# Will this change to a Trainium2 kernel pass its check?

The kernel runs 3 model parts in a row (unet, mamba780, pythia1b) on the 8 cores of one Trainium2 chip. It is written with Tile and Bass and kept as a source tree under src/, which a build step joins into one file. The check builds it, runs it in the instruction-level simulator with the race detector on, and compares the outputs with a reference. The source before the change passes.

## The change

~~~diff
--- a/src/mamba/rows.py
+++ b/src/mamba/rows.py
@@ -19,8 +19,8 @@
         freed.append(s.act.up(A.copy(out=part[:, 2 * n : 2 * n + 2, i, :], in_=bank[:, 0:384].rearrange("p (s c) -> p s c", c=GROUP))))
         s.act.owns(bank)
         s.pe.owns(bank)
-    s.pe.owns(yg, wo)
-    s.act.owns(part)
+    s.pe.done(yg, wo)
+    s.act.done(part)
 def finish(k, pid):
     nc, a = k.nc, k.arena
     V, tot, total, y1s = nc.vector, a["ma.tot"], a["ma.sum"], a["ma.y1s"]
--- a/src/pythia/load.py
+++ b/src/pythia/load.py
@@ -13,16 +13,16 @@
 def cache(k, ins):
     v = k.arena["py.v"]
     k.stream.load("py.v", [(v, v[:, :, :], ins["pythia1b_v_past"][:, 0, :, :].rearrange("b s e -> s b e"))])
-def attention(k, ins):
+def attention(k, ins, names):
     a = k.arena
     tiles = lambda n: ins["pythia1b_" + n][:, :].rearrange("(t p) n -> p t n", p=128)
-    k.stream.load("py.w", [(a[f"py.{n}"], a[f"py.{n}"][:, :, :], tiles(m)) for n, m in (("wq", "w_q"), ("wk", "w_k"), ("wv", "w_v"), ("wo", "w_o"))])
+    for n in names:
+        w = a["py." + n.replace("_", "")]
+        k.stream.load("py." + n, [(w, w[:, :, :], tiles(n))])
 def up(k, ins):
     w = k.arena["py.wup"]
     k.stream.load("py.wup", [(w, w[:, :, :], ins["pythia1b_w_up"][:, :].rearrange("(t p) n -> p t n", p=128))])
-def down(k, ins):
-    rows = ins["pythia1b_w_down"][:, :].rearrange("(t p) n -> p t n", p=128)
-    for i, part in enumerate((slice(0, EARLY), slice(EARLY, UP))):
-        w = k.arena[f"py.wdown{i}"]
-        k.stream.load("py.wdown", [(w, w[:, :, :], rows[:, part, :])])
+def down(k, ins, part):
+    w, rows = k.arena[f"py.wdown{part}"], ins["pythia1b_w_down"][:, :].rearrange("(t p) n -> p t n", p=128)
+    k.stream.load("py.wdown", [(w, w[:, :, :], rows[:, slice(EARLY, UP) if part else slice(0, EARLY), :])])
 
--- a/src/schedule.py
+++ b/src/schedule.py
@@ -45,6 +45,7 @@
     pythia_load.keys(k, ins)
     unet_load.output(k, ins)
     mamba_load.steps(k, ins)
+    pythia_load.cache(k, ins)
     unet_setup.columns(k)
     unet_setup.spread(k, 6, 3, 4)
     mamba_setup.vectors(k, 6)
@@ -55,25 +56,27 @@
     gate(a["un.H0b1"])
     mamba_load.inputs(k, ins)
     mamba_load.outputs(k, ins)
+    pythia_load.attention(k, ins, ("w_v", "w_o"))
     unet.attention(k)
     warm(k, "warm4", 12)
     unet.finish(k)
     pythia_setup.turn_keys(k, 0, 6)
     warm(k, "warm5", 16)
     gate(a["y0.3"])
-    pythia_load.attention(k, ins)
-    pythia_load.cache(k, ins)
+    pythia_load.attention(k, ins, ("w_q", "w_k"))
     pythia_load.up(k, ins)
     mamba.enter(k)
     unet.store(k, outs)
     mamba.body(k)
-    pythia_load.down(k, ins)
+    pythia_load.down(k, ins, 0)
     mamba.share(k)
+    gate(a["ma.pays"])
+    pythia_load.down(k, ins, 1)
     mamba.reduce(k)
     pythia.enter(k, lambda s, part: busy(k, s, (3, 8)[part]))
     pythia.project(k)
+    pythia.attention(k)
     mamba.rows_out(k)
-    pythia.attention(k)
     tc.no_sync_barrier()
     pythia.outputs(k)
     warm(k, "warm6", 18)
--- a/src/unet/attend.py
+++ b/src/unet/attend.py
@@ -1,22 +1,29 @@
 from concourse import mybir
 from src.common.tables import EXP, preload
+from src.unet import qkv
 ALU = mybir.AluOpType
 ACT = mybir.ActivationFunctionType
-UNITS = ((0, 0), (1, 0), (0, 1), (1, 1), (2, 0), (2, 1), (0, 2), (1, 2), (0, 3), (1, 3))
+UNITS = ((0, 0), (1, 0), (0, 1), (1, 1), (0, 2), (1, 2), (2, 0), (2, 1), (0, 3), (1, 3))
 SCORE, TURN, OUT, MIX = (0, 1, 2), (3, 4), (5, 6), 7
 N = len(UNITS)
-def run(k):
+def run(k, H):
     nc, a = k.nc, k.arena
     T, A, V, bank, ident = nc.tensor, nc.scalar, nc.vector, a.bank, a["ident"]
     kT, qT, kq3, q3, v = (a["un." + n] for n in ("kT", "qT", "kq3", "q3", "v"))
     p, pT, mix, total, nmax = (a["un." + n] for n in ("p", "pT", "mix", "sum", "nmax"))
     with k.sections.open("un.attend") as s:
         preload(k, EXP)
+        ready = qkv.run(k, s, H)
+        s.act.hold(T, ready["qT"])
+        s.dve.hold(T, ready["kT"])
         scored, highest, raised, turned, copied, mixed, scaled = ([0] * N for _ in range(7))
         def score(u):
             h, i = UNITS[u]
             if u >= 3:
                 s.act.hold(T, raised[u - 3])
+            if h == 2:
+                s.aux.hold(T)
+                s.act.hold(T, ready["third"])
             q, key = (q3[:, 128 * i : 128 * i + 128], kq3[0:64, :]) if h == 2 else (qT[64 * h : 64 * h + 64, 128 * i : 128 * i + 128], kT[64 * h : 64 * h + 64, :])
             scored[u] = s.pe.up(T.matmul(bank[SCORE[u % 3]][:, :], lhsT=q, rhs=key, start=True, stop=True))
         def soften(u):
@@ -61,7 +68,7 @@
             s.dve.up(V.tensor_copy(out=out[:, :], in_=half[0:n, 0 : 128 * len(tiles)]))
             s.dve.done(out)
         pair, third = slice(0, 128), slice(128, 192)
-        after = {3: (a["un.mixsa"], pair, (0, 1)), 5: (a["un.mixs3"], third, (0, 1)), 7: (a["un.mixsb"], pair, (2,)), 9: (a["un.mixsc"], pair, (3,))}
+        after = {3: (a["un.mixsa"], pair, (0, 1)), 5: (a["un.mixsb"], pair, (2,)), 7: (a["un.mixs3"], third, (0, 1)), 9: (a["un.mixsc"], pair, (3,))}
         for u in (0, 1):
             score(u)
             soften(u)
@@ -76,5 +83,8 @@
                 if u - 1 in after:
                     send(*after[u - 1])
         s.pe.owns(kT, qT, kq3, q3, v, ident)
-        s.all_own(p, pT, mix, total, nmax, *bank)
+        s.act.owns(qT, kq3)
+        s.dve.owns(kT, v)
+        for c in (s.pe, s.act, s.dve):
+            c.owns(p, pT, mix, total, nmax, *bank)
 
--- a/src/unet/layer.py
+++ b/src/unet/layer.py
@@ -1,6 +1,5 @@
-import concourse.bass as bass
 from src.common.exchange import gather
-from src.unet import attend, conv, norm, out, qkv
+from src.unet import attend, conv, norm, out
 CHANNELS = "R (p a) c -> S (R p) a c"
 def spread(k, n, m):
     a = k.arena
@@ -20,12 +19,10 @@
     spread(k, 0, 0)
 def attention(k):
     a, tc = k.arena, k.tc
-    qkv.run(k, both(k, 0))
-    k.nc.scalar.dma_start(out=a["un.q3"][:, :], in_=a["un.kq3"][64:128, bass.ds(k.apid % 2 * 256, 256)])
-    attend.run(k)
+    attend.run(k, both(k, 0))
     third, slots = a["un.mixall3"][:, :, :].rearrange("p g (h n) -> p (g h) n", h=2), "R p n -> S p R n"
     pair = lambda t: (a[f"un.mixall{t}"][:, :, :], a[f"un.mixs{t}"][:, :], slots, None)
-    gather(tc, pair("a"), (third, a["un.mixs3"][:, :], slots, None), pair("b"), pair("c"))
+    gather(tc, pair("a"), pair("b"), (third, a["un.mixs3"][:, :], slots, None), pair("c"))
 def finish(k):
     a = k.arena
     out.run(k)
--- a/src/unet/qkv.py
+++ b/src/unet/qkv.py
@@ -1,44 +1,46 @@
+import concourse.bass as bass
 from concourse import mybir
 from src.unet.config import EOF_SCALE, ROW
 ALU = mybir.AluOpType
 ACT = mybir.ActivationFunctionType
-def run(k, H):
+def run(k, s, H):
     nc, a = k.nc, k.arena
-    T, bank = nc.tensor, a.bank
-    kT, qT, kq3, v, col = a["un.kT"], a["un.qT"], a["un.kq3"], a["un.v"], a["un.colf"]
-    with k.sections.open("un.qkv") as s:
-        made = [0] * 7
-        for side in (0, 1):
-            for b, w in enumerate((a["un.w3"], a["un.wk"], a["un.wq"])):
-                out = bank[b][:, 256 * side : 256 * side + 256]
-                for t in range(ROW):
-                    ins = T.matmul(out, lhsT=w[:, t, :], rhs=H[side][t % 2][:, t // 2, 1:257], start=t == 0, stop=t == ROW - 1)
-                if side:
-                    made[b] = s.pe.up(ins)
-                    s.pe.owns(w)
-            for i in (2 * side, 2 * side + 1):
-                acc = bank[3 + i][:, 0:192]
-                for t in range(ROW):
-                    at = 1 + 128 * (i % 2)
-                    ins = T.matmul(acc, lhsT=H[side][t % 2][:, t // 2, at : at + 128], rhs=a["un.wv"][:, t, :], start=t == 0, stop=t == ROW - 1)
-                made[3 + i] = s.pe.up(ins)
-        A, V = nc.scalar, nc.vector
-        def values(i):
-            s.pe.hold(V, made[3 + i])
-            s.dve.up(V.tensor_tensor(out=v[:, i, :], in0=bank[3 + i][:, 0:192], in1=a["un.bvb"][:, :], op=ALU.add))
-        values(0)
-        values(1)
-        s.pe.hold(A, made[0])
-        s.act.up(A.activation(out=kq3[64:128, :], in_=bank[0][64:128, :], func=ACT.Identity, bias=col[64:128, 2:3], scale=EOF_SCALE))
-        s.act.up(A.activation(out=kq3[0:64, :], in_=bank[0][0:64, :], func=ACT.Identity, bias=col[0:64, 2:3], scale=1.0))
-        s.act.done(kq3)
-        s.pe.hold(A, made[1])
-        s.act.up(A.activation(out=kT[:, :], in_=bank[1][:, :], func=ACT.Identity, bias=col[:, 0:1], scale=1.0))
-        s.pe.hold(A, made[2])
-        s.act.up(A.activation(out=qT[:, :], in_=bank[2][:, :], func=ACT.Identity, bias=col[:, 1:2], scale=EOF_SCALE))
-        values(2)
-        values(3)
-        s.pe.owns(*H[0], *H[1], a["un.wv"], *bank[0:7])
-        s.act.owns(kT, qT, col, *bank[0:3])
-        s.dve.owns(v, a["un.bvb"], *bank[3:7])
+    T, bank, A, V = nc.tensor, a.bank, nc.scalar, nc.vector
+    kT, qT, kq3, q3, v, col = a["un.kT"], a["un.qT"], a["un.kq3"], a["un.q3"], a["un.v"], a["un.colf"]
+    made = [0] * 7
+    for side in (0, 1):
+        for b, w in enumerate((a["un.w3"], a["un.wk"], a["un.wq"])):
+            out = bank[b][:, 256 * side : 256 * side + 256]
+            for t in range(ROW):
+                ins = T.matmul(out, lhsT=w[:, t, :], rhs=H[side][t % 2][:, t // 2, 1:257], start=t == 0, stop=t == ROW - 1)
+            if side:
+                made[b] = s.pe.up(ins)
+                s.pe.owns(w)
+        for i in (2 * side, 2 * side + 1):
+            acc = bank[3 + i][:, 0:192]
+            for t in range(ROW):
+                at = 1 + 128 * (i % 2)
+                ins = T.matmul(acc, lhsT=H[side][t % 2][:, t // 2, at : at + 128], rhs=a["un.wv"][:, t, :], start=t == 0, stop=t == ROW - 1)
+            made[3 + i] = s.pe.up(ins)
+    def values(i):
+        s.pe.hold(V, made[3 + i])
+        return s.dve.up(V.tensor_tensor(out=v[:, i, :], in0=bank[3 + i][:, 0:192], in1=a["un.bvb"][:, :], op=ALU.add))
+    values(0)
+    values(1)
+    s.pe.hold(A, made[0])
+    s.act.up(A.activation(out=kq3[64:128, :], in_=bank[0][64:128, :], func=ACT.Identity, bias=col[64:128, 2:3], scale=EOF_SCALE))
+    s.act.chain(A)
+    s.aux.up(A.dma_start(out=q3[:, :], in_=kq3[64:128, bass.ds(k.apid % 2 * 256, 256)]), 16)
+    s.pe.hold(V, made[1])
+    s.dve.up(V.tensor_scalar(out=kT[:, :], in0=bank[1][:, :], scalar1=col[:, 0:1], scalar2=None, op0=ALU.add))
+    s.pe.hold(A, made[2])
+    n = s.act.up(A.activation(out=qT[:, :], in_=bank[2][:, :], func=ACT.Identity, bias=col[:, 1:2], scale=EOF_SCALE))
+    third = s.act.up(A.activation(out=kq3[0:64, :], in_=bank[0][0:64, :], func=ACT.Identity, bias=col[0:64, 2:3], scale=1.0))
+    values(2)
+    m = values(3)
+    s.pe.owns(*H[0], *H[1], a["un.wv"])
+    s.act.owns(col)
+    s.aux.owns(kq3, q3)
+    s.dve.owns(a["un.bvb"], col)
+    return {"qT": n, "kT": m, "third": third}
 
~~~

## Review

The change moves weight loads, merges the unet.qkv section into unet.attend and switches owns to done in mamba/rows.py. This look is to find where sections, their channels and the methods owns, done, hold, up, chain and all_own are defined.

~~~text
$ grep -rnE 'def (owns|done|hold|up|chain|all_own|open|load|gate|gather|busy|warm)\b|\baux\b|class ' src
src/mamba/mix.py:29:def gate(k, s, m, gated):
src/pythia/load.py:20:def up(k, ins):
src/common/warm.py:1:def warm(k, name, count, bank=7):
src/common/warm.py:4:def busy(k, s, count, bank=7):
src/common/kit.py:5:class Kit:
src/common/arena.py:26:class Arena:
src/common/stream.py:3:class Stream:
src/common/stream.py:14:    def load(self, name, rows):
src/common/order.py:3:LINES = ("pe", "act", "dve", "pool", "aux")
src/common/order.py:6:class Count:
src/common/order.py:9:    def up(self, ins, by=1):
src/common/order.py:13:    def hold(self, engine, n=None):
src/common/order.py:17:    def owns(self, *tensors):
src/common/order.py:19:    def done(self, *tensors):
src/common/order.py:21:    def chain(self, engine):
src/common/order.py:23:class Section:
src/common/order.py:27:        self.pe, self.act, self.dve, self.pool, self.aux = counts
src/common/order.py:29:    def all_own(self, *tensors):
src/common/order.py:30:        for c in (self.pe, self.act, self.dve, self.pool, self.aux):
src/common/order.py:33:class Sections:
src/common/order.py:38:    def open(self, name):
src/common/exchange.py:4:def gather(tc, *parts, stream=None):
src/build.py:43:class Module:
src/build.py:112:            self.edit(n.lineno, line.index(n.name.encode(), line.index(b"class " if isinstance(n, ast.ClassDef) else b"def ", n.col_offset) + 4), n.name, self.prefix + n.name)
src/build.py:158:def load(name):
~~~

The last look placed Count, Section and Sections in src/common/order.py, with owns at line 17, done at 19 and chain at 21. This look is to find what owns and done tell Tile, and what the aux line and section exit do.

~~~text
$ cat -n src/common/order.py | sed -n '1,70p'
1	from contextlib import contextmanager
2	SETS = 6
3	LINES = ("pe", "act", "dve", "pool", "aux")
4	def views(tensors):
5	    return [t[:] for t in {t.name: t for t in tensors}.values()]
6	class Count:
7	    def __init__(self, tc, name):
8	        self.sem, self.n, self.tensors, self.early = tc.alloc_semaphore(name), 0, [], {}
9	    def up(self, ins, by=1):
10	        ins.then_inc(self.sem, by)
11	        self.n += by
12	        return self.n
13	    def hold(self, engine, n=None):
14	        n = self.n if n is None else n
15	        if n > 0:
16	            engine.wait_ge(self.sem, n)
17	    def owns(self, *tensors):
18	        self.tensors += tensors
19	    def done(self, *tensors):
20	        self.early.setdefault(self.n, []).extend(tensors)
21	    def chain(self, engine):
22	        self.hold(engine)
23	class Section:
24	    def __init__(self, counts):
25	        for c in counts:
26	            c.n, c.tensors, c.early = 0, [], {}
27	        self.pe, self.act, self.dve, self.pool, self.aux = counts
28	        self.rows, self.values, self.sums = [], [], []
29	    def all_own(self, *tensors):
30	        for c in (self.pe, self.act, self.dve, self.pool, self.aux):
31	            if c.n:
32	                c.owns(*tensors)
33	class Sections:
34	    def __init__(self, tc):
35	        self.tc, self.turn = tc, 0
36	        self.sets = [[Count(tc, f"{line}{i}") for line in LINES] for i in range(SETS)]
37	    @contextmanager
38	    def open(self, name):
39	        counts = self.sets[self.turn % SETS]
40	        self.turn += 1
41	        done, s = {}, Section(counts)
42	        with self.tc.tile_critical(name=name, done=done):
43	            yield s
44	            for c in counts:
45	                for n, tensors in sorted({**c.early, **({c.n: c.early.get(c.n, []) + c.tensors} if c.n else {})}.items()):
46	                    done[(c.sem, n)] = views(tensors)
~~~

The last look showed owns releasing at a line's final count and done at the count of that moment, from six rotating count sets. This look is to find in src/mamba/rows.py which counts still rise after the changed done lines, and who writes part.

~~~text
$ cat -n src/mamba/rows.py | sed -n '1,62p'
1	import concourse.bass as bass
2	from concourse import mybir
3	from src.mamba.config import GROUP, VAL
4	ALU = mybir.AluOpType
5	BANKS = (1, 2, 5, 6)
6	RING = len(BANKS)
7	def partial(k, s, first, last):
8	    nc, a = k.nc, k.arena
9	    T, A, yg, wo, part = nc.tensor, nc.scalar, a["ma.yg"], a["ma.wo"], a["ma.part"]
10	    freed = s.rows
11	    for n in range(first, last):
12	        at, (i, n) = len(freed), divmod(n, 4)
13	        bank = a.bank[BANKS[at % RING]]
14	        if at >= RING:
15	            s.act.hold(T, freed[at - RING])
16	        for m in range(VAL):
17	            ins = T.matmul(bank[:, 0:384], lhsT=yg[:, m, 128 * i : 128 * i + 128], rhs=wo[:, m, 384 * n : 384 * n + 384], start=m == 0, stop=m == VAL - 1)
18	        s.pe.hold(A, s.pe.up(ins))
19	        freed.append(s.act.up(A.copy(out=part[:, 2 * n : 2 * n + 2, i, :], in_=bank[:, 0:384].rearrange("p (s c) -> p s c", c=GROUP))))
20	        s.act.owns(bank)
21	        s.pe.owns(bank)
22	    s.pe.owns(yg, wo)
23	    s.act.owns(part)
24	def finish(k, pid):
25	    nc, a = k.nc, k.arena
26	    V, tot, total, y1s = nc.vector, a["ma.tot"], a["ma.sum"], a["ma.y1s"]
27	    with k.sections.open("ma.y1") as s:
28	        for i in range(3):
29	            y0 = a[f"y0.{i}"]
30	            s.dve.up(V.scalar_tensor_tensor(
31	                out=y1s[:, i, :], in0=total[:, i, :], scalar=tot[:, 24 + i : 25 + i], in1=y0[:, bass.ds(pid * GROUP, GROUP)], op0=ALU.mult, op1=ALU.add))
32	            s.dve.owns(y0)
33	        s.dve.owns(tot, total, y1s)
~~~

The shift of semaphore sets and the new order of sections depend on src/schedule.py. This look is to find the order of all sections and loads, the gate helper, and which sections run before and after pythia.attention and mamba.rows_out.

~~~text
$ cat -n src/schedule.py | sed -n '1,80p'
1	from src.common import consts
2	from src.common.kit import Kit
3	from src.common.warm import busy, warm
4	from src.mamba import layer as mamba
5	from src.mamba import load as mamba_load
6	from src.mamba import plan as mamba_plan
7	from src.mamba import setup as mamba_setup
8	from src.pythia import layer as pythia
9	from src.pythia import load as pythia_load
10	from src.pythia import plan as pythia_plan
11	from src.pythia import setup as pythia_setup
12	from src.unet import layer as unet
13	from src.unet import load as unet_load
14	from src.unet import plan as unet_plan
15	from src.unet import setup as unet_setup
16	def place(a):
17	    unet_plan.place(a)
18	    mamba_plan.weights(a)
19	    mamba_plan.place(a)
20	    pythia_plan.weights(a)
21	    pythia_plan.place(a)
22	def run(tc, ins, outs):
23	    k = Kit(tc)
24	    a, gate = k.arena, k.stream.after
25	    place(a)
26	    unet_load.first(k, ins)
27	    unet_load.conv(k, ins, "un.w1", "unet_w_c1")
28	    unet_load.conv(k, ins, "un.w2", "unet_w_c2")
29	    consts.build(k)
30	    unet_setup.pads(k)
31	    pythia_setup.blank(k)
32	    unet_load.vectors(k, ins)
33	    unet_load.columns(k, ins)
34	    mamba_load.vectors(k, ins)
35	    unet.enter(k)
36	    pythia_load.vectors(k, ins)
37	    gate(a["un.H0b1"])
38	    unet_load.queries(k, ins)
39	    unet_load.values(k, ins)
40	    consts.scan(k)
41	    unet_setup.spread(k, 7, 0, 3)
42	    warm(k, "warm1", 12)
43	    unet.conv1(k)
44	    gate(a["un.H1b1"])
45	    pythia_load.keys(k, ins)
46	    unet_load.output(k, ins)
47	    mamba_load.steps(k, ins)
48	    unet_setup.columns(k)
49	    unet_setup.spread(k, 6, 3, 4)
50	    mamba_setup.vectors(k, 6)
51	    warm(k, "warm2", 6)
52	    unet.conv2(k)
53	    pythia_setup.vectors(k, 6)
54	    warm(k, "warm3", 8)
55	    gate(a["un.H0b1"])
56	    mamba_load.inputs(k, ins)
57	    mamba_load.outputs(k, ins)
58	    unet.attention(k)
59	    warm(k, "warm4", 12)
60	    unet.finish(k)
61	    pythia_setup.turn_keys(k, 0, 6)
62	    warm(k, "warm5", 16)
63	    gate(a["y0.3"])
64	    pythia_load.attention(k, ins)
65	    pythia_load.cache(k, ins)
66	    pythia_load.up(k, ins)
67	    mamba.enter(k)
68	    unet.store(k, outs)
69	    mamba.body(k)
70	    pythia_load.down(k, ins)
71	    mamba.share(k)
72	    mamba.reduce(k)
73	    pythia.enter(k, lambda s, part: busy(k, s, (3, 8)[part]))
74	    pythia.project(k)
75	    mamba.rows_out(k)
76	    pythia.attention(k)
77	    tc.no_sync_barrier()
78	    pythia.outputs(k)
79	    warm(k, "warm6", 18)
80	    mamba.store(k, outs)
~~~

The last reads showed that partial takes a range and, before the change, releases yg, wo and part through owns, and that rows_out stood before attention; the diff puts done in place of owns and attention before rows_out. This look is to find every site of partial, ma.yg, ma.part, ma.pays and the moved pythia tiles.

~~~text
$ grep -rnE 'partial\(|ma\.(yg|part|pays)"|rows_out|py\.v"|py\.w|un\.kq3|un\.q3|un\.mixall3|"q3"|sections\.open|\bapid\b|def place|def weights' src
src/mamba/tail.py:12:def partial(k):
src/mamba/tail.py:14:    T, V, y2, yg, wo, ones, pay = nc.tensor, nc.vector, a["ma.y2"], a["ma.yg"], a["ma.wo"], a["ones"], a["ma.pay"]
src/mamba/tail.py:16:    with k.sections.open("ma.partial") as s:
src/mamba/tail.py:33:    T, V, pays, tot, xp, res = nc.tensor, nc.vector, a["ma.pays"], a["ma.tot"], a["xp"], a["ma.res"]
src/mamba/tail.py:35:    with k.sections.open("ma.finish") as s:
src/mamba/layer.py:12:    tail.partial(k)
src/mamba/layer.py:14:    gather(k.tc, (a["ma.pays"][:, :, :].bitcast(words), a["ma.pay"][:, :].bitcast(words), "R p n -> S p R n", None))
src/mamba/layer.py:16:    tail.finish(k, lambda s: rows.partial(k, s, 0, 12))
src/mamba/layer.py:19:    part, total = a["ma.part"][:, :, :, :].rearrange("p s i c -> p (s i c)"), a["ma.sum"][:, :, :].rearrange("p i c -> p (i c)")
src/mamba/layer.py:21:def rows_out(k):
src/mamba/project.py:13:    with k.sections.open("ma.project") as s:
src/mamba/setup.py:10:    with k.sections.open("ma.heads") as s:
src/mamba/setup.py:27:    with k.sections.open("ma.blank") as s:
src/mamba/rows.py:7:def partial(k, s, first, last):
src/mamba/rows.py:9:    T, A, yg, wo, part = nc.tensor, nc.scalar, a["ma.yg"], a["ma.wo"], a["ma.part"]
src/mamba/rows.py:27:    with k.sections.open("ma.y1") as s:
src/mamba/plan.py:7:def weights(a):
src/mamba/plan.py:14:def place(a):
src/mamba/plan.py:18:    at = a.pack("u", at, ("ma.fade", [128, 6, 768], BF16), ("ma.y", [128, VAL, POS], BF16), ("ma.y2", [128, VAL, POS], BF16), ("ma.yg", [128, VAL, POS], BF16))
src/mamba/plan.py:25:    at = a.pack("u", 32768, ("ma.part", [128, 8, 3, 192], BF16), ("ma.sum", [128, 3, 192], BF16), ("ma.y1s", [128, 3, 192], BF16))
src/mamba/plan.py:26:    at = a.pack("u", at, ("ma.pay", [128, 342], BF16), ("ma.pays", [128, 8, 342], BF16))
src/mamba/prep.py:13:    with k.sections.open("ma.prep") as s:
src/mamba/prep.py:61:    with k.sections.open("ma.wrap") as s:
src/pythia/norm.py:15:    with k.sections.open("py.norm") as s:
src/pythia/norm.py:52:    with k.sections.open("py.residual") as s:
src/pythia/mlp.py:10:    T, A, V, w, hm, pre, hid = nc.tensor, nc.scalar, nc.vector, a["py.wup"], a["py.hm"], a["py.pre"], a["py.hid"]
src/pythia/mlp.py:29:    T, V, mix, hid, wo, wd, part = nc.tensor, nc.vector, a["py.mix"], a["py.hid"], a["py.wo"], [a["py.wdown0"], a["py.wdown1"]], a["py.part"]
src/pythia/mlp.py:31:    with k.sections.open("py.outputs") as s:
src/pythia/setup.py:8:    with k.sections.open("py.blank") as s:
src/pythia/setup.py:18:    with k.sections.open("py.rope") as s:
src/pythia/setup.py:32:    with k.sections.open(f"py.keys{first}") as s:
src/pythia/plan.py:11:def weights(a):
src/pythia/plan.py:12:    a.pack("w3", 0, *((f"py.{n}", [128, IN, HEAD], BF16) for n in ("wq", "wk", "wv")), ("py.wo", [128, PART, 2048], BF16))
src/pythia/plan.py:13:    a.pack("kv", 0, ("py.keys", [128, PART, B, PAST], BF16), ("py.v", [128, B, HEAD], BF16))
src/pythia/plan.py:15:    a.pack("u", 0, ("py.wup", [128, IN, 1024], BF16))
src/pythia/plan.py:16:    a.pack("w1", 0, ("py.wdown0", [128, EARLY, 2048], BF16), ("py.wdown1", [128, UP - EARLY, 2048], BF16))
src/pythia/plan.py:21:def place(a):
src/pythia/finish.py:8:    with k.sections.open("py.finish") as s:
src/pythia/attend.py:10:    q, key, keys, v = a["py.q"], a["py.k"], a["py.keys"], a["py.v"]
src/pythia/attend.py:13:    with k.sections.open("py.attend") as s:
(76 lines in all)
~~~

This look is to find in src/common/stream.py how loads queue, which engine issues them, and what gate, named after in that class, waits for.

~~~text
$ cat -n src/common/stream.py | sed -n '1,45p'
1	from src.common.order import views
2	RING = 8
3	class Stream:
4	    def __init__(self, tc):
5	        self.tc, self.nc, self.turn, self.gate = tc, tc.nc, 0, None
6	        self.ring = [tc.alloc_semaphore(f"load{i}") for i in range(RING)]
7	    def after(self, tensor):
8	        self.gate = tensor
9	    def _begin(self):
10	        if self.gate is not None:
11	            self.nc.sync.keepalive_nop([self.nc.sync.lower_ap(self.gate[:])])
12	        self.gate = None
13	        return self.nc.sync
14	    def load(self, name, rows):
15	        for tensor, view, src in rows:
16	            sem = self.ring[self.turn % RING]
17	            self.turn += 1
18	            done = {(sem, 16): [tensor[:]] + ([self.gate[:]] if self.gate is not None else [])}
19	            with self.tc.tile_critical(name=f"{name}{self.turn}", done=done):
20	                self._begin().dma_start(out=view, in_=src).then_inc(sem, 16)
21	    def group(self, name, rows, queue=None):
22	        sem = self.ring[self.turn % RING]
23	        self.turn += 1
24	        tensors = [r[0] for r in rows] + ([self.gate] if queue is None and self.gate is not None else [])
25	        with self.tc.tile_critical(name=name, done={(sem, 16 * len(rows)): views(tensors)}):
26	            q = queue or self._begin()
27	            for _, view, src in rows:
28	                q.dma_start(out=view, in_=src).then_inc(sem, 16)
~~~

The grep, cut at 40 of 76 lines, placed partial inside ma.finish and py.wq, py.wk, py.wv, py.wo in region w3; Stream.load issues on nc.sync. In the merged section, score(0) writes bank 0 after act count qT, while the later third activation reads bank 0. What waits stand before the first score, and who uses banks 3 to 7, in src/unet/attend.py?

~~~text
$ cat -n src/unet/attend.py | sed -n '1,80p'
1	from concourse import mybir
2	from src.common.tables import EXP, preload
3	ALU = mybir.AluOpType
4	ACT = mybir.ActivationFunctionType
5	UNITS = ((0, 0), (1, 0), (0, 1), (1, 1), (2, 0), (2, 1), (0, 2), (1, 2), (0, 3), (1, 3))
6	SCORE, TURN, OUT, MIX = (0, 1, 2), (3, 4), (5, 6), 7
7	N = len(UNITS)
8	def run(k):
9	    nc, a = k.nc, k.arena
10	    T, A, V, bank, ident = nc.tensor, nc.scalar, nc.vector, a.bank, a["ident"]
11	    kT, qT, kq3, q3, v = (a["un." + n] for n in ("kT", "qT", "kq3", "q3", "v"))
12	    p, pT, mix, total, nmax = (a["un." + n] for n in ("p", "pT", "mix", "sum", "nmax"))
13	    with k.sections.open("un.attend") as s:
14	        preload(k, EXP)
15	        scored, highest, raised, turned, copied, mixed, scaled = ([0] * N for _ in range(7))
16	        def score(u):
17	            h, i = UNITS[u]
18	            if u >= 3:
19	                s.act.hold(T, raised[u - 3])
20	            q, key = (q3[:, 128 * i : 128 * i + 128], kq3[0:64, :]) if h == 2 else (qT[64 * h : 64 * h + 64, 128 * i : 128 * i + 128], kT[64 * h : 64 * h + 64, :])
21	            scored[u] = s.pe.up(T.matmul(bank[SCORE[u % 3]][:, :], lhsT=q, rhs=key, start=True, stop=True))
22	        def soften(u):
23	            s.pe.hold(V, scored[u])
24	            highest[u] = s.dve.up(V.tensor_reduce(out=nmax[:, u : u + 1], in_=bank[SCORE[u % 3]][:, :], axis=mybir.AxisListType.X, op=ALU.max, negate=True))
25	            s.dve.hold(A, highest[u])
26	            if u >= 3:
27	                s.pe.hold(A, turned[u - 3])
28	            raised[u] = s.act.up(A.activation(out=p[:, u % 3, :], in_=bank[SCORE[u % 3]][:, :], func=ACT.Exp, bias=nmax[:, u : u + 1], scale=1.0, accum_out=total[:, u : u + 1]))
29	        def turn(u):
30	            s.act.hold(T, raised[u])
31	            if u >= 2:
32	                s.act.hold(T, copied[u - 2])
33	            half = a.half(TURN[u % 2])
34	            for r in range(4):
35	                ins = T.transpose(out=half[:, 128 * r : 128 * r + 128], in_=p[:, u % 3, 128 * r : 128 * r + 128], identity=ident[:, :])
36	            turned[u] = s.pe.up(ins)
37	            s.pe.hold(A, turned[u])
38	            if u >= 3:
39	                s.pe.hold(A, mixed[u - 3])
40	            copied[u] = s.act.up(A.copy(out=pT[:, u % 3, :], in_=half[:, 0:512]))
41	        def weigh(u):
42	            h, i = UNITS[u]
43	            s.act.hold(T, copied[u])
44	            if u >= 2:
45	                s.dve.hold(T, scaled[u - 2])
46	            out = bank[OUT[u % 2]][:, 0:64]
47	            for r in range(4):
48	                ins = T.matmul(out, lhsT=pT[:, u % 3, 128 * r : 128 * r + 128], rhs=v[:, r, 64 * h : 64 * h + 64], start=r == 0, stop=r == 3)
49	            mixed[u] = s.pe.up(ins)
50	            s.act.hold(V, raised[u])
51	            s.dve.up(V.reciprocal(out=total[:, u : u + 1], in_=total[:, u : u + 1]))
52	            s.dve.chain(V)
53	            s.pe.hold(V, mixed[u])
54	            scaled[u] = s.dve.up(V.tensor_scalar(out=mix[:, i, 64 * h : 64 * h + 64], in0=out, scalar1=total[:, u : u + 1], scalar2=None, op0=ALU.mult))
55	        def send(out, cols, tiles):
56	            s.dve.hold(T)
57	            half, n = a.half(MIX), out.shape[0]
58	            for at, i in enumerate(tiles):
59	                ins = T.transpose(out=half[0:n, 128 * at : 128 * at + 128], in_=mix[:, i, cols], identity=ident[:, :])
60	            s.pe.hold(V, s.pe.up(ins))
61	            s.dve.up(V.tensor_copy(out=out[:, :], in_=half[0:n, 0 : 128 * len(tiles)]))
62	            s.dve.done(out)
63	        pair, third = slice(0, 128), slice(128, 192)
64	        after = {3: (a["un.mixsa"], pair, (0, 1)), 5: (a["un.mixs3"], third, (0, 1)), 7: (a["un.mixsb"], pair, (2,)), 9: (a["un.mixsc"], pair, (3,))}
65	        for u in (0, 1):
66	            score(u)
67	            soften(u)
68	        for u in range(N + 1):
69	            if u + 2 < N:
70	                score(u + 2)
71	                soften(u + 2)
72	            if u < N:
73	                turn(u)
74	            if u:
75	                weigh(u - 1)
76	                if u - 1 in after:
77	                    send(*after[u - 1])
78	        s.pe.owns(kT, qT, kq3, q3, v, ident)
79	        s.all_own(p, pT, mix, total, nmax, *bank)
~~~

The read and the diff together show no wait of PE before score(0) and score(1) beyond act count qT and the values(3) dve count, so bank 0 hazard stands by these lines. The remaining sides are the detector and Tile's own handling. Does lib/ show how a race is decided, by time overlap or by semaphore order?

~~~text
$ grep -rnE '(race|Race).*(detect|check|semaphor|order|overlap|happens|clock)|happens.before|vector clock' lib/concourse
(library or docs, not printed)
~~~

The search was cut, and the ordering rule itself was not shown. The merge also makes un.p, un.pT and un.mix live beside the qkv inputs. Do they share bytes in src/unet/plan.py?

~~~text
$ cat -n src/unet/plan.py | sed -n '1,60p'
1	from src.common.arena import BF16, F32
2	from src.unet.config import HALF, POS, ROW, SIDE, TAPS
3	def place(a):
4	    a.pack(
5	        "vec", 0,
6	        ("un.g1", [80, 2], BF16), ("un.b1", [80, 2], BF16), ("un.g2", [80, 2], BF16), ("un.b2", [80, 2], BF16),
7	        ("un.g3", [80, 2], BF16), ("un.b3", [80, 2], BF16),
8	        ("un.bq", [128, 1], BF16), ("un.bk", [128, 1], BF16), ("un.b3kq", [128, 1], BF16), ("un.colf", [128, 3], F32),
9	        ("un.cb1", [2, 160], BF16), ("un.cb2", [1, 160], BF16), ("un.bo", [1, 160], BF16), ("un.bv", [1, 192], BF16),
10	        ("un.st", [80, 8, 6], F32), ("un.mv", [80, 2], F32), ("un.gm", [80, 2], F32), ("un.ga", [80, 2], F32), ("un.var", [80, 1], F32), ("un.A", [80, 2], F32), ("un.B", [80, 2], F32),
11	        ("un.sum", [128, 10], F32), ("un.nmax", [128, 10], F32),
12	    )
13	    end = a.pack(
14	        "u", 0,
15	        ("un.w1", [128, TAPS, ROW, 160], BF16), ("un.w2", [128, TAPS, ROW, 160], BF16),
16	        ("un.wk", [128, ROW, 128], BF16), ("un.wq", [128, ROW, 128], BF16), ("un.w3", [128, ROW, 128], BF16), ("un.wv", [128, ROW, 192], BF16),
17	        ("un.wo", [128, 8, 160], BF16), ("un.wo3", [64, 4, 160], BF16),
18	        ("un.x", [128, 4, 160], BF16), ("un.y", [128, 4, 160], BF16), ("un.x1", [128, 4, 160], BF16),
19	        *((f"un.{n}", [128, w], F32) for n, w in (("cbb1", 160), ("cbb2", 160), ("bob", 160), ("bvb", 192))),
20	        *((f"un.hs{n}{h}{j}", [HALF, SIDE], BF16) for n in "01" for h in "ab" for j in "01"),
21	        *((f"un.H{n}{h}{j}", [128, ROW // 2, SIDE], BF16) for n in "01" for h in "ab" for j in "01"),
22	    )
23	    a.pack(
24	        "u", 0,
25	        ("un.mixalla", [128, 8, 256], BF16), ("un.mixallb", [128, 8, 128], BF16), ("un.mixallc", [128, 8, 128], BF16), *((f"un.y0s{i}", [128, 160], BF16) for i in range(4)),
26	    )
27	    a.pack(
28	        "u", end,
29	        ("un.kT", [128, POS], BF16), ("un.qT", [128, POS], BF16), ("un.kq3", [128, POS], BF16), ("un.q3", [64, 256], BF16),
30	        ("un.v", [128, 4, 192], BF16),
31	        ("un.p", [128, 3, POS], BF16), ("un.pT", [128, 3, POS], BF16),
32	        ("un.mix", [128, 4, 192], BF16), ("un.mixsa", [128, 256], BF16), ("un.mixsb", [128, 128], BF16), ("un.mixsc", [128, 128], BF16), ("un.mixs3", [64, 256], BF16), ("un.mixall3", [64, 4, POS], BF16),
33	    )
34	    a.pack("keep", 0, *((f"y0.{i}", [128, 1536], BF16) for i in range(4)))
~~~

In src/unet/plan.py un.p, un.pT and un.mix are packed from end, after the qkv inputs, so the sections' own tiles do not share bytes. The earlier py.wv, py.wo and py.v loads and the done releases remain. Which tensors share regions w3, kv, w1 and u?

~~~text
$ grep -rnE '"(w1|w2|w3|kv|u)"|def (pack|half|tile|region|__init__|__getitem__)|tile_pool|\.tile\(|^(EARLY|UP|ROW|VAL|IN|HEAD|PART|B|PAST|POS)\b' src
src/main.py:14:def tile_stack_unet_mamba780_pythia1b_kernel(tc, ins, outs):
src/mamba/config.py:1:POS, CH, INNER = 384, 1536, 3072
src/mamba/config.py:3:IN = CH // 128
src/mamba/config.py:6:VAL = MINE // 128
src/mamba/tail.py:7:PART, SUM = 3, 4
src/mamba/plan.py:8:    a.pack("w1", 0, ("ma.wu", [128, IN, MINE + 256], BF16), ("ma.wz", [128, IN, MINE], BF16), ("ma.h", [128, IN, POS], BF16))
src/mamba/plan.py:9:    a.pack("w2", 0, ("ma.wdt", [128, IN, 6], BF16), ("ma.wo", [128, VAL, 1536], BF16))
src/mamba/plan.py:15:    at = a.pack("u", 32768, ("ma.junk", [128, 1280], BF16), ("ma.dg", [128, 3, 128], F32), ("ma.R", [128, POS], F32), ("ma.x", [128, 2, POS], F32))
src/mamba/plan.py:16:    at = a.pack("u", at, ("ma.acc", [128, VAL + 2, POS], F32))
src/mamba/plan.py:17:    at = a.pack("u", at, ("ma.uc", [128, VAL + 2, POS], BF16), ("ma.sg", [128, VAL, POS], BF16), ("ma.vd", [128, 3, MINE], BF16), ("ma.link", [128, 768], BF16))
src/mamba/plan.py:18:    at = a.pack("u", at, ("ma.fade", [128, 6, 768], BF16), ("ma.y", [128, VAL, POS], BF16), ("ma.y2", [128, VAL, POS], BF16), ("ma.yg", [128, VAL, POS], BF16))
src/mamba/plan.py:20:        "u", at,
src/mamba/plan.py:25:    at = a.pack("u", 32768, ("ma.part", [128, 8, 3, 192], BF16), ("ma.sum", [128, 3, 192], BF16), ("ma.y1s", [128, 3, 192], BF16))
src/mamba/plan.py:26:    at = a.pack("u", at, ("ma.pay", [128, 342], BF16), ("ma.pays", [128, 8, 342], BF16))
src/mamba/plan.py:27:    a.pack("u", 32768 + 2560 + 1536 + 1536 + 3072 + 7680, ("ma.y1", [128, 3, 1536], BF16))
src/pythia/config.py:1:B, CH, PAST = 24, 2048, 128
src/pythia/config.py:2:IN = CH // 128
src/pythia/config.py:3:HEAD = 256
src/pythia/config.py:4:PART = HEAD // 128
src/pythia/config.py:5:UP = 1024 // 128
src/pythia/config.py:9:EARLY = 3
src/pythia/plan.py:12:    a.pack("w3", 0, *((f"py.{n}", [128, IN, HEAD], BF16) for n in ("wq", "wk", "wv")), ("py.wo", [128, PART, 2048], BF16))
src/pythia/plan.py:13:    a.pack("kv", 0, ("py.keys", [128, PART, B, PAST], BF16), ("py.v", [128, B, HEAD], BF16))
src/pythia/plan.py:14:    a.pack("w3", 0, ("py.raw", [128, B, HEAD], BF16))
src/pythia/plan.py:15:    a.pack("u", 0, ("py.wup", [128, IN, 1024], BF16))
src/pythia/plan.py:16:    a.pack("w1", 0, ("py.wdown0", [128, EARLY, 2048], BF16), ("py.wdown1", [128, UP - EARLY, 2048], BF16))
src/pythia/plan.py:24:        "u", 59456,
src/pythia/plan.py:31:    a.pack("w2", 0, ("py.all", [128, 8, IN * B], BF16))
src/pythia/plan.py:32:    a.pack("kv", 0, ("py.rowsout", [B, 2048], BF16))
src/common/kit.py:6:    def __init__(self, tc):
src/common/arena.py:11:    ("w1", 33792),
src/common/arena.py:12:    ("w2", 9376),
src/common/arena.py:13:    ("w3", 32768),
src/common/arena.py:14:    ("kv", 24576),
src/common/arena.py:15:    ("u", 88448),
src/common/arena.py:27:    def __init__(self, nc):
src/common/arena.py:32:    def pack(self, zone, start, *rows):
src/common/arena.py:40:    def __getitem__(self, name):
src/common/arena.py:42:    def half(self, i):
src/common/stream.py:4:    def __init__(self, tc):
(51 lines in all)
~~~

Those lines place py.raw at 0 of w3 with 24*256*2 = 12288 bytes, below py.wv at 2*16*256*2 = 16384, so the early py.wv and py.wo miss it; arena.py's rule was not shown. Does docs/ say how the detector treats a PSUM read and a matmul write with no semaphore between them?

~~~text
$ grep -rnE '[Rr]ace (detector|condition|detection)|racy|[Rr]aces |data race' docs
(library or docs, not printed)
~~~

docs/trainium-docs/memories/02-psum.md, lines 189 to 206, answered: unordered accesses by two engines to one bank and quadrant are reported, whatever their bytes. Open still is the done release of yg, wo and part and the gate on ma.pays. What does ma.finish in src/mamba/tail.py do around its use of partial?

~~~text
$ cat -n src/mamba/tail.py | sed -n '12,71p'
12	def partial(k):
13	    nc, a = k.nc, k.arena
14	    T, V, y2, yg, wo, ones, pay = nc.tensor, nc.vector, a["ma.y2"], a["ma.yg"], a["ma.wo"], a["ones"], a["ma.pay"]
15	    bank, last = a.bank[PART], slice(POS - TAIL, POS)
16	    with k.sections.open("ma.partial") as s:
17	        for m in range(VAL):
18	            T.matmul(bank[:, N : N + TAIL], lhsT=ones[:, :], rhs=y2[:, m, last], start=m == 0, stop=m == VAL - 1)
19	        for i in range(3):
20	            for m in range(VAL):
21	                T.matmul(bank[:, N + TAIL + i : N + TAIL + i + 1], lhsT=y2[:, m, 128 * i : 128 * i + 128], rhs=ones[:, 0:1], start=m == 0, stop=m == VAL - 1)
22	        for n in range(12):
23	            for m in range(VAL):
24	                ins = T.matmul(bank[:, TAIL * n : TAIL * n + TAIL], lhsT=wo[:, m, 128 * n : 128 * n + 128], rhs=yg[:, m, last], start=m == 0, stop=m == VAL - 1)
25	        s.pe.hold(V, s.pe.up(ins))
26	        s.dve.up(V.tensor_copy(out=pay[:, 0:N], in_=bank[:, 0:N]))
27	        s.dve.up(V.tensor_copy(out=squares(pay[:, :]), in_=bank[:, N : N + SQ]))
28	        s.pe.owns(y2, yg, wo, ones)
29	        s.dve.owns(pay)
30	        s.all_own(bank)
31	def finish(k, fill):
32	    nc, a = k.nc, k.arena
33	    T, V, pays, tot, xp, res = nc.tensor, nc.vector, a["ma.pays"], a["ma.tot"], a["xp"], a["ma.res"]
34	    bank = a.bank[SUM]
35	    with k.sections.open("ma.finish") as s:
36	        fill(s)
37	        preload(k, LOGS)
38	        for r in range(8):
39	            ins = T.matmul(bank[:, 0:N], lhsT=a["ident"][:, :], rhs=pays[:, r, 0:N], start=r == 0, stop=r == 7)
40	        s.pe.up(ins)
41	        s.dve.up(V.tensor_reduce(out=tot[:, :], in_=squares(pays[:, :, :]).rearrange("p r c -> p c r"), axis=mybir.AxisListType.X, op=ALU.add))
42	        s.dve.hold(nc.scalar)
43	        rsqrt_act(k, s, tot[:, :], tot[:, :], 1.0 / INNER)
44	        s.act.hold(V)
45	        s.pe.hold(V)
46	        sums = bank[:, 0:N].rearrange("p (n t) -> p n t", t=TAIL)
47	        scale = tot[:, 0:TAIL].unsqueeze(1).to_broadcast([128, 12, TAIL])
48	        mid = a["ma.mid"]
49	        s.dve.up(V.tensor_tensor(out=mid[:, :, :], in0=sums, in1=scale, op=ALU.mult))
50	        s.dve.chain(V)
51	        s.dve.up(V.tensor_tensor(out=xp[:, 0:12, :], in0=mid[:, :, :], in1=res[:, :, :], op=ALU.add))
52	        s.dve.chain(V)
53	        s.dve.up(V.tensor_copy(out=xp[:, 12:16, :], in_=xp[:, 0:4, :]))
54	        s.pe.owns(a["ident"])
55	        s.dve.owns(xp, mid, res)
56	        s.all_own(pays, tot, bank)
~~~

src/mamba/tail.py answered: ma.finish calls partial first, then adds a further pe count, and no later line read there touches yg, wo or part, so the early done counts follow their last use in that section. A remaining question is whether the check reports the unordered bank 0 access.

## Verdict

1. The change merges un.qkv into un.attend, moves pythia loads and mamba.rows_out, and releases yg, wo and part earlier.
2. Before, two critical sections with separate owns lists (act owned banks 0 to 2 at its final count) separated the qkv reads from attention's writes.
3. Now manual waits do it. On act the order is kq3[64:128] (count 1), qT (2), kq3[0:64] (3, "third"). The third activation reads bank[0][0:64, :]. PE holds act at qT, 2, and dve at values(3). score(0) has u = 0 and h = 0, so it takes neither the raised hold nor the third hold, and writes all of bank[SCORE[0]] = bank 0. Among the section's counts, the DVE lines before values(3) wait for pe alone. Nothing orders count 3 before that matmul. docs 02-psum.md says unordered accesses of two engines to one bank and quadrant are reported.
4. Bank 1 is covered by the dve wait, bank 2 by qT, banks 3 to 6 by values(3). q3 has the aux hold.
5. un.p and later tiles lie past end, clear of the qkv inputs. py.raw ends at 12288, below py.wv at 16384.
6. ma.finish: partial runs first; the done counts follow its last matmul and copy.
7. Open: the wdown1 gate on ma.pays, the rows_out order, semaphore set rotation and Tile's clearing; no cycle was seen, but their lines were not all read.
8. The bank 0 race weighs most and likely fires.

Forecast: data race.

## The check

~~~text
tile_stack_unet_mamba780_pythia1b.py: 43 modules, 1650 lines
E   concourse.bass_interp.WorkerRaceCondition: Worker process crashed during simulation: 1 (exit code 1), 2 (exit code 1), 3 (exit code 1), 4 (exit code 1), 5 (exit code 1), 6 (exit code 1), 7 (exit code 1), 8 (exit code 1)
E   Worker 1 raised bass_rust.PsumBankConflict: PSUM bank conflict (core 0): PE WRITE(bank0) and the earlier Activation READ(bank0) both use PSUM bank 0, partitions 0-31, and nothing orders them: the earlier instruction is Activation instruction #29 and engine PE is only synchronized with Activation instructions through #28. Two engines may not access one 2048-byte PSUM bank within the same 32-partition quadrant at the same time, reads included and whether or not their bytes overlap (here partitions 0-63 on Activation and 0-127 on PE): the bank is one single-ported RAM per partition and the hardware does not arbitrate. On trn2 the NEFF runs to completion and NRT reports TRAINIUM_NC_ERROR_TYPE_PSUM_COLLISION (NRT_EXEC_COMPLETED_WITH_ERR, code 1004), a colliding read can return corrupted data and a colliding Activation or DVE write is mostly dropped; measured for every pairing of a PE write, an Activation read or write and a DVE read or write in one block, clean across quadrants and across banks. Order the two with a semaphore wait, or put them on different banks. (neuron-cc's schedule
E   Prior Instruction I-1188 : ACT Activation out=[dt.bfloat16@timed_kernel/un_kq3_178_set:[[512, 64], [1, 512]]] in=[dt.float32@bank0_set:[[512, 64], [1, 512]], dt.float32@timed_kernel/un_colf_124_set+2:[[3, 64], [1, 1]], 1, 0] func=ActivationFunctionType.Identity  update:S[act5]++1 layer=timed_kernel
E   Current Instruction I-1195 :  PE Matmult wait:S[dve5]>=16 out=[dt.float32@bank0_set:[[512, 128], [1, 512]]] in=[dt.bfloat16@timed_kernel/un_kT_176_set:[[512, 64], [1, 512]], dt.bfloat16@timed_kernel/un_qT_177_set:[[512, 64], [1, 128]]] start_tensor_calc=True stop_tensor_calc=True tile_size=(64, 128) tile_position=(0, 0)  update:S[pe5]++1 layer=timed_kernel
E   Prior READ AP: PhysicalAccessPattern(ap=[[512, 64], [1, 512]], offset=0, dtype=dt.float32, dynamic_ap_info=None, memref='bank0', memsetref='bank0_set', shape_register=None, bass_ap=None)
E   Current WRITE AP: PhysicalAccessPattern(ap=[[512, 128], [1, 512]], offset=0, dtype=dt.float32, dynamic_ap_info=None, memref='bank0', memsetref='bank0_set', shape_register=None, bass_ap=None)
E   Prior Instruction Traceback:
E     File "test_sim_stack_unet_mamba780_pythia1b.py", line 1161, in test_tile_stack_unet_mamba780_pythia1b
E       _rtest()
E     File "test_sim_stack_unet_mamba780_pythia1b.py", line 867, in test_tile_stack_unet_mamba780_pythia1b
E       _ret = tile_stack_unet_mamba780_pythia1b_kernel(tc, ins, outs)
E     File "src/main.py:15, in tile_stack_unet_mamba780_pythia1b_kernel
E       schedule__run(tc, ins, outs)
E     File "src/schedule.py:60, in schedule__run
E       unet_layer__attention(k)
E     File "src/unet/layer.py:22, in unet_layer__attention
E       unet_attend__run(k, unet_layer__both(k, 0))
E     File "src/unet/attend.py:16, in unet_attend__run
E       ready = unet_qkv__run(k, s, H)
E     File "src/unet/qkv.py:38, in unet_qkv__run
E       third = s.act.up(A.activation(out=kq3[0:64, :], in_=bank[0][0:64, :], func=unet_qkv__ACT.Identity, bias=col[0:64, 2:3], scale=1.0))
E   Current Instruction Traceback:
E     File "test_sim_stack_unet_mamba780_pythia1b.py", line 1161, in test_tile_stack_unet_mamba780_pythia1b
E       _rtest()
E     File "test_sim_stack_unet_mamba780_pythia1b.py", line 867, in test_tile_stack_unet_mamba780_pythia1b
E       _ret = tile_stack_unet_mamba780_pythia1b_kernel(tc, ins, outs)
E     File "src/main.py:15, in tile_stack_unet_mamba780_pythia1b_kernel
E       schedule__run(tc, ins, outs)
E     File "src/schedule.py:60, in schedule__run
E       unet_layer__attention(k)
E     File "src/unet/layer.py:22, in unet_layer__attention
E       unet_attend__run(k, unet_layer__both(k, 0))
E     File "src/unet/attend.py:73, in unet_attend__run
E       score(u)
E     File "src/unet/attend.py:28, in score
E       scored[u] = s.pe.up(T.matmul(bank[unet_attend__SCORE[u % 3]][:, :], lhsT=q, rhs=key, start=True, stop=True))
E   (The other workers' errors are in this exception's `raised`, and on stderr.)
1 failed
~~~

## Finding the cause

The output answered: PE is ordered with act only through the qT activation while the third activation, one later, still reads bank 0; the writer is score at src/unet/attend.py. Which lines in src/unet use SCORE, ready and third, so that a different bank order can be judged?

~~~text
$ grep -rnE 'SCORE|ready|third|UNITS|bank\[|a\.half' src/unet
src/unet/norm.py:12:        half = k.arena.half(TURN[j])
src/unet/norm.py:16:        s.dve.up(nc.vector.bn_stats(out=st[:, 2 * i + j, :], in_=k.arena.half(TURN[j])[0:HALF, 128 * i : 128 * i + 128]))
src/unet/norm.py:21:    T = [a.half(b) for b in TURN]
src/unet/norm.py:29:    mix = a.bank[MIX]
src/unet/norm.py:43:    ready = dve.n
src/unet/norm.py:44:    dve.hold(nc.scalar, ready)
src/unet/norm.py:54:                dve.hold(V, ready)
src/unet/norm.py:57:    s.all_own(A, B, a.bank[TURN[0]], a.bank[TURN[1]])
src/unet/norm.py:59:    dve.owns(st, mv, gm, ga, var, gain, bias, a.bank[MIX])
src/unet/norm.py:60:    s.pe.owns(mv, a["gmix"], a["ident"], a.bank[MIX])
src/unet/layer.py:23:    third, slots = a["un.mixall3"][:, :, :].rearrange("p g (h n) -> p (g h) n", h=2), "R p n -> S p R n"
src/unet/layer.py:25:    gather(tc, pair("a"), pair("b"), (third, a["un.mixs3"][:, :], slots, None), pair("c"))
src/unet/setup.py:28:            s.pe.up(nc.tensor.matmul(a.bank[bank][:, 0 : dst.shape[1]], lhsT=a["ones"][0:n, 0:128], rhs=src[0:n, :], start=True, stop=True))
src/unet/setup.py:30:            s.dve.up(nc.vector.tensor_copy(out=dst[:, :], in_=a.bank[bank][:, 0 : dst.shape[1]]))
src/unet/setup.py:34:        s.all_own(a.bank[bank])
src/unet/conv.py:16:            copied.append(s.dve.up(nc.vector.tensor_tensor(out=y[:, i, :], in0=a.bank[i][:, 0:160], in1=bias[:, :], op=ALU.add)))
src/unet/conv.py:21:            acc = a.bank[i][:, 0:160]
src/unet/conv.py:41:            s.pe.owns(a.bank[i])
src/unet/conv.py:42:            s.dve.owns(a.bank[i])
src/unet/attend.py:6:UNITS = ((0, 0), (1, 0), (0, 1), (1, 1), (0, 2), (1, 2), (2, 0), (2, 1), (0, 3), (1, 3))
src/unet/attend.py:7:SCORE, TURN, OUT, MIX = (0, 1, 2), (3, 4), (5, 6), 7
src/unet/attend.py:8:N = len(UNITS)
src/unet/attend.py:16:        ready = qkv.run(k, s, H)
src/unet/attend.py:17:        s.act.hold(T, ready["qT"])
src/unet/attend.py:18:        s.dve.hold(T, ready["kT"])
src/unet/attend.py:21:            h, i = UNITS[u]
src/unet/attend.py:26:                s.act.hold(T, ready["third"])
src/unet/attend.py:28:            scored[u] = s.pe.up(T.matmul(bank[SCORE[u % 3]][:, :], lhsT=q, rhs=key, start=True, stop=True))
src/unet/attend.py:31:            highest[u] = s.dve.up(V.tensor_reduce(out=nmax[:, u : u + 1], in_=bank[SCORE[u % 3]][:, :], axis=mybir.AxisListType.X, op=ALU.max, negate=True))
src/unet/attend.py:35:            raised[u] = s.act.up(A.activation(out=p[:, u % 3, :], in_=bank[SCORE[u % 3]][:, :], func=ACT.Exp, bias=nmax[:, u : u + 1], scale=1.0, accum_out=total[:, u : u + 1]))
src/unet/attend.py:40:            half = a.half(TURN[u % 2])
src/unet/attend.py:49:            h, i = UNITS[u]
src/unet/attend.py:53:            out = bank[OUT[u % 2]][:, 0:64]
src/unet/attend.py:64:            half, n = a.half(MIX), out.shape[0]
src/unet/attend.py:70:        pair, third = slice(0, 128), slice(128, 192)
src/unet/attend.py:71:        after = {3: (a["un.mixsa"], pair, (0, 1)), 5: (a["un.mixsb"], pair, (2,)), 7: (a["un.mixs3"], third, (0, 1)), 9: (a["un.mixsc"], pair, (3,))}
src/unet/load.py:23:    two, third = heads(k.pid)
src/unet/load.py:27:        (a["un.b3kq"], a["un.b3kq"][0:64, :], col("unet_b_k")[third, :]), (a["un.b3kq"], a["un.b3kq"][64:128, :], col("unet_b_q")[third, :]),
src/unet/load.py:29:        (a["un.bv"], a["un.bv"][:, 128:192], ins["unet_b_v"][:].rearrange("(o c) -> o c", o=1)[:, third]),
src/unet/load.py:35:    two, third = heads(k.pid)
(54 lines in all)
~~~

The listing answered: in src/unet/attend.py SCORE is used in score and soften alone, through the same index u % 3; the diff of the change shows that the third hold sits under h == 2. Can the first two units use banks 1 and 2, with bank 0 left to unit 2 behind the third hold?

PsumBankConflict names the PE write of bank 0 by score (src/unet/attend.py line 28) and the earlier act read of bank 0 by the kq3[0:64] activation (src/unet/qkv.py line 38). The merged section counts act as kq3[64:128], qT, kq3[0:64], and line 17 of attend.py makes PE wait for the qT count, one short of third. Unit 0 takes SCORE[0] = bank 0, and the hold for third stands under h == 2, which unit 6 is the first to meet. Before the change the two critical sections and their bank owners separated read and write. The reordering in qkv.py together with the partial hold in attend.py set the conflict off. Banks 1 and 2 are read by the kT line (before values(3) on dve) and by qT, both awaited.

~~~diff
--- a/src/unet/attend.py
+++ b/src/unet/attend.py
@@ -4,7 +4,7 @@
 ALU = mybir.AluOpType
 ACT = mybir.ActivationFunctionType
 UNITS = ((0, 0), (1, 0), (0, 1), (1, 1), (0, 2), (1, 2), (2, 0), (2, 1), (0, 3), (1, 3))
-SCORE, TURN, OUT, MIX = (0, 1, 2), (3, 4), (5, 6), 7
+SCORE, TURN, OUT, MIX = (1, 2, 0), (3, 4), (5, 6), 7
 N = len(UNITS)
 def run(k, H):
     nc, a = k.nc, k.arena
@@ -21,9 +21,10 @@
             h, i = UNITS[u]
             if u >= 3:
                 s.act.hold(T, raised[u - 3])
+            if u == 2:
+                s.act.hold(T, ready["third"])
             if h == 2:
                 s.aux.hold(T)
-                s.act.hold(T, ready["third"])
             q, key = (q3[:, 128 * i : 128 * i + 128], kq3[0:64, :]) if h == 2 else (qT[64 * h : 64 * h + 64, 128 * i : 128 * i + 128], kT[64 * h : 64 * h + 64, :])
             scored[u] = s.pe.up(T.matmul(bank[SCORE[u % 3]][:, :], lhsT=q, rhs=key, start=True, stop=True))
         def soften(u):
~~~

The bank 0 conflict should go away: units 0 and 1 write banks 1 and 2, and unit 2 writes bank 0 after third. The in-order PE queue puts units 6 and 7 behind that hold too. The check likely passes; later parts of the change have not yet run, so another fault could still show there.

~~~text
tile_stack_unet_mamba780_pythia1b.py: 43 modules, 1651 lines
Relative error of output 0 in the simulator: 3.511e-03
Relative error of output 1 in the simulator: 5.360e-03
Relative error of output 2 in the simulator: 5.964e-03
1 passed
~~~

The fix was run again with one part left out at a time (lines of the changed kernel):
- src/unet/attend.py:7: needed; without it: E   concourse.bass_interp.WorkerRaceCondition: Worker process crashed during simulation: 1 (exit code 1), 2 (exit code 1), 3 (exit code 1), 4 (exit code 1), 5 (exit code 1), 6 (exit code 1), 7 (exit c
- src/unet/attend.py:24: needed; without it: E   concourse.bass_interp.WorkerRaceCondition: Worker process crashed during simulation: 1 (exit code 1), 2 (exit code 1), 3 (exit code 1), 4 (exit code 1), 5 (exit code 1), 6 (exit code 1), 7 (exit c
- src/unet/attend.py:26: not needed, the check passes without it.

What is left of the fix, which passes:

~~~diff
--- a/src/unet/attend.py
+++ b/src/unet/attend.py
@@ -4,7 +4,7 @@
 ALU = mybir.AluOpType
 ACT = mybir.ActivationFunctionType
 UNITS = ((0, 0), (1, 0), (0, 1), (1, 1), (0, 2), (1, 2), (2, 0), (2, 1), (0, 3), (1, 3))
-SCORE, TURN, OUT, MIX = (0, 1, 2), (3, 4), (5, 6), 7
+SCORE, TURN, OUT, MIX = (1, 2, 0), (3, 4), (5, 6), 7
 N = len(UNITS)
 def run(k, H):
     nc, a = k.nc, k.arena
@@ -21,6 +21,8 @@
             h, i = UNITS[u]
             if u >= 3:
                 s.act.hold(T, raised[u - 3])
+            if u == 2:
+                s.act.hold(T, ready["third"])
             if h == 2:
                 s.aux.hold(T)
                 s.act.hold(T, ready["third"])
~~~

## Why

In the changed kernel, src/unet/qkv.py queues on act the qT activation before the kq3[0:64] activation, which reads bank 0. Before unit 0, src/unet/attend.py made PE wait for act up to the qT count; the wait for third stood under h == 2, first met at unit 6. Unit 0 wrote bank 0 with nothing ordering it after that read, and PsumBankConflict named this write and this read. The check passed with SCORE set to (1, 2, 0) and a wait for third at unit 2. Leaving out either brought back WorkerRaceCondition, in messages cut before the bank.

In these runs bank 0 conflicted when its first score waited one act count short of the last qkv read, and held when the wait for third or, before the change, the earlier section's release covered that read.

Read before the verdict: src/common/order.py:1-70, src/mamba/rows.py:1-62, src/schedule.py:1-80, src/common/stream.py:1-45, src/unet/attend.py:1-80, src/unet/plan.py:1-60, src/mamba/tail.py:12-71.
